# Will this change to a Trainium2 kernel pass its check?

The kernel runs 3 model parts in a row (granite350, mixerl, yuan) on the 8 cores of one Trainium2 chip. It is written with Tile and Bass and kept as a source tree under src/, which a build step joins into one file. The check builds it, runs it in the instruction-level simulator with the race detector on, and compares the outputs with a reference. The source before the change passes.

## The change

~~~diff
--- a/src/granite350/attention.py
+++ b/src/granite350/attention.py
@@ -1,6 +1,7 @@
 from src.common import transpose, warm
 from src.common.types import ACT, BF
 from src.granite350 import keys, probs, query, scores
+from src.results import blank
 def run(S, nc, k):
     m, c, ar, st = k.g, k.consts, k.arena, k.attn
     first, second, empty = keys.turn(S, nc, k, 0, 4)
@@ -35,6 +36,8 @@
     st = k.attn
     S.pe.wait(S.dve, st.max_done[7])
     first, second, empty = keys.turn(S, nc, k, 1, 0)
+    S.pool.wait(S.pe, S.pe.n)
+    blank(S, nc, *k.y.y2)
     turned = [query.turn(S, nc, k, kv, kv, st.rotated) for kv in (2, 3)]
     st.ready[2], st.ready[3] = [first, empty, *turned], [second]
 def flip(S, nc, k, kp):
--- a/src/granite350/order.py
+++ b/src/granite350/order.py
@@ -29,7 +29,7 @@
     def first():
         mixer_fold.scale(S, nc, k)
         S.pool.wait(S.dve, S.dve.n)
-        blank(S, nc, k.y.y0, *k.y.y2)
+        blank(S, nc, k.y.y0)
     with k.beats.section("granite_early") as S:
         mlp.early(S, nc, k, (first, lambda: fold.scale(S, nc, k, 0)))
     ex.pair(g.got[mlp.rows(mlp.EARLY, True), :], g.part[mlp.rows(mlp.EARLY, False), :])
--- a/src/granite350/plan.py
+++ b/src/granite350/plan.py
@@ -30,8 +30,8 @@
         xs=[at(cell, f"xs{e}", [128, 8, 64]) for e, cell in enumerate(("xo", "part"))],
         xr=[ar.place(f"g_xr{e}", [128, 8, 64], BF, RECV + 28736 + 1024 * e) for e in range(2)],
         xT=[at("hT", "xT0", [128, 8, 128]), at("qT", "xT1", [128, 8, 128], at=2048)],
-        got=ar.place("g_got", [128, 1024], BF, RECV + 30784),
-        fr=ar.place("g_fr", [128, 1], F32, RECV + 32832),
+        got=ar.place("g_got", [128, 1024], BF, RECV),
+        fr=ar.place("g_fr", [128, 1], F32, RECV + 30784),
         fo=at("small2", "fo", [128, 1], F32, 448),
         sg=[at("p", f"sg{i}", [128, 512], F32, 2048 * i) for i in range(2)],
         hid=[at("mixN", f"hid{i}", [128, 512], at=1024 * i) for i in range(2)],
--- a/src/mixerl/channels.py
+++ b/src/mixerl/channels.py
@@ -3,7 +3,7 @@
 from src.common.types import ACT, BF, F32
 from src.mixerl import config as C
 from src.yuan import fold as yuan_fold
-NORM_BANKS = (4, 5, 0)
+NORM_BANKS = (4, 5, 4)
 def factors(S, nc, k):
     m, c = k.m, k.consts
     for j in range(C.TILES):
@@ -55,28 +55,26 @@
 def first(S, nc, k):
     m, c, ar = k.m, k.consts, k.arena
     k.hT_ready = {}
-    scaled = [yuan_fold.scale(S, nc, k, i) for i in (2, 3)]
+    scaled = yuan_fold.scale(S, nc, k, 3)
     factors(S, nc, k)
     norm(S, nc, k, C.FIRST)
+    S.dve.wait(S.act, scaled)
+    yuan_fold.add(S, nc, k, 3)
     up(S, nc, k, C.FIRST)
-    S.pe.wait(S.act, k.gelu_done[0])
-    norm(S, nc, k, C.LAST)
-    S.dve.wait(S.act, scaled[1])
-    for i in (2, 3):
-        yuan_fold.add(S, nc, k, i)
     for j in C.FIRST:
         down(S, nc, k, j)
     k.gelu_done = []
-    S.leave(S.pe, m.hT, c.ident, c.zeros, k.stream.tiles["m_up"], *ar.pairs[0:2], *m.hj)
+    S.leave(S.pe, m.hT, c.ident, c.zeros, k.stream.tiles["m_up"], *ar.pairs[0:2], *m.hj[0:2])
     S.leave(S.act, m.hT, m.gc, m.b_up, *ar.pairs[0:2])
-    S.leave(S.dve, m.x2full, m.hT, m.small, *ar.pairs[0:2], *m.hj)
+    S.leave(S.dve, m.x2full, m.hT, m.small, *ar.pairs[0:2], *m.hj[0:2])
     S.leave(S.pool, m.small, c.half)
 def last(S, nc, k):
-    m, ar = k.m, k.arena
-    k.hT_ready = {j: (S.act, 0) for j in C.LAST}
+    m, c, ar = k.m, k.consts, k.arena
+    norm(S, nc, k, C.LAST)
     up(S, nc, k, C.LAST)
     k.gelu_done = []
     nc.scalar.preload_act_table(ACT.Silu)
-    S.leave(S.pe, m.hT, m.gc, k.stream.tiles["m_up"], *ar.pairs[0:2])
+    S.leave(S.pe, m.hT, m.gc, c.ident, k.stream.tiles["m_up"], *ar.pairs[0:3], m.hj[2])
     S.leave(S.act, m.gc, m.b_up, *ar.pairs[0:2])
+    S.leave(S.dve, m.x2full, m.hT, m.small, m.hj[2], ar.pairs[2])
 
--- a/src/mixerl/order.py
+++ b/src/mixerl/order.py
@@ -24,6 +24,7 @@
     yuan_fold.section(k, 1, 2)
     with section("granite_late_down") as S:
         mlp.late_down(S, nc, k)
+    yuan_fold.section(k, 2, 3)
     ex.pair(g.got[mlp.rows(mlp.LATE, True), :], g.part[mlp.rows(mlp.LATE, False), :])
     warm.waiting(k, 6, 12)
     k.stream.batch("y_in6", sent=(m.x2b,))
@@ -32,15 +33,12 @@
     for j in C.FIRST:
         ex.scatter(m.got[j], m.part[j])
     k.stream.batch("y_in7", sent=m.part[0:2])
-    yuan_fold.section(k, 4, 6)
     with section("mixer_last") as S:
         channels.last(S, nc, k)
+    yuan_fold.section(k, 4, 5)
     warm.waiting(k, 7, 8)
-    with section("granite_late_output") as S:
-        mlp.output(S, nc, k, mlp.LATE)
-    for j in C.FIRST:
-        with section(f"mixer_output{j}") as S:
-            output.run(S, nc, k, j)
+    with section("mixer_output") as S:
+        output.first(S, nc, k)
     ex.gather_rows(m.y1[0], m.y1o[0])
     with section("yuan_pad") as S:
         yuan_hidden.pad_weights(S, nc, k)
@@ -48,6 +46,8 @@
     with section("mixer_down2") as S:
         channels.down(S, nc, k, 2)
     ex.scatter(m.got[2], m.part[2])
-    yuan_fold.section(k, 6, 8)
+    yuan_fold.section(k, 5, 8)
+    with section("granite_late_output") as S:
+        mlp.output(S, nc, k, mlp.LATE)
     warm.waiting(k, 7, 20)
 
--- a/src/mixerl/output.py
+++ b/src/mixerl/output.py
@@ -1,8 +1,18 @@
 from src.common import reduce
-def run(S, nc, k, j, bank=6):
+from src.common.types import ALU
+def first(S, nc, k, bank=6):
     m, c, ar = k.m, k.consts, k.arena
-    out = m.y1o[0][:, j, :] if j < 2 else m.y1o[1][:]
-    reduce.run(S, nc, c.ident, ar.bank(bank)[:, 0:128], [m.got[j][:, q, :] for q in range(8)], m.x2[:, j, :], out)
-    S.leave(S.pe, m.got[j], c.ident, ar.pairs[bank // 2])
-    S.leave(S.dve, m.x2, m.y1o[j // 2], ar.pairs[bank // 2])
+    out = ar.bank(bank)[:, 0:256]
+    for j in range(2):
+        for q in range(8):
+            last = nc.tensor.matmul(out[:, 128 * j : 128 * j + 128], lhsT=c.ident[:], rhs=m.got[j][:, q, :], start=j + q == 0, stop=j + q == 8)
+    S.dve.wait(S.pe, S.pe.mark(last))
+    S.dve.mark(nc.vector.tensor_tensor(m.y1o[0][:], out.rearrange("p (j f) -> p j f", j=2), m.x2[:, 0:2, :], op=ALU.add))
+    S.leave(S.pe, *m.got[0:2], c.ident, ar.pairs[bank // 2])
+    S.leave(S.dve, m.x2, m.y1o[0], ar.pairs[bank // 2])
+def last(S, nc, k, bank):
+    m, c, ar = k.m, k.consts, k.arena
+    reduce.run(S, nc, c.ident, ar.bank(bank)[:, 0:128], [m.got[2][:, q, :] for q in range(8)], m.x2[:, 2, :], m.y1o[1][:])
+    S.leave(S.pe, m.got[2], c.ident, ar.pairs[bank // 2])
+    S.leave(S.dve, m.x2, m.y1o[1], ar.pairs[bank // 2])
 
--- a/src/yuan/order.py
+++ b/src/yuan/order.py
@@ -7,7 +7,7 @@
         norm.turn(S, nc, k)
         hidden.run(S, nc, k)
         S.pe.wait(S.dve, k.hid_done[3])
-        mixer_output.run(S, nc, k, 2, bank=0)
+        mixer_output.last(S, nc, k, bank=0)
         for h in range(2):
             hidden.down(S, nc, k, 0, h, first=True)
     ex.gather(y.y0[:], k.g.y0[:])
~~~

## Review

The diff moves g_got from RECV + 30784 to RECV in src/granite350/plan.py and moves the blanking of y2 from src/granite350/order.py into src/granite350/attention.py. Which tiles are placed by offsets from RECV, and which lines use got, y2, blank and y0 over src/?

~~~text
$ grep -rnE 'RECV|blank\(|def blank|\by2\b|\by0\b|g\.got|\.fr\b' src
src/common/arena.py:3:RING, CONST, RECV, WORK = 0, 106496, 110592, 163328
src/common/arena.py:6:    x=2048, y0=2048, hT=2048, rope_a=4096, rope_b=4096, kr=512, v=512, qr=2048, vx=4160, kT=8192, qT=4096, p=4096,
src/results.py:2:def blank(S, nc, *tiles):
src/results.py:12:        start(out=rows, in_=y.y0[:, c - 1, :] if c else g.y0[:])
src/results.py:17:        start(out=dst[:, 128:1024], in_=y.y2[i][:].rearrange("p c f -> p (c f)"))
src/setup.py:2:from src.common.arena import CONST, RECV, Arena, Region
src/setup.py:20:    region = Region(ar, CONST, RECV)
src/setup.py:43:    buffers = [g.kall, g.vall, *g.xr, g.fr, g.got, m.xt, m.ht, m.x2full, *m.got, *m.y1, *y.got, y.y0, *y.y2]
src/granite350/mlp.py:11:    small, fr = k.g.small, k.g.fr
src/granite350/mlp.py:108:        k.y0_ready.append((line, line.settle(eng.tensor_tensor(m.y0[own, half], m.got[own, half], m.x1[own, half], op=ALU.add))))
src/granite350/mlp.py:109:        S.leave(line, m.y0, m.got, m.x1)
src/granite350/order.py:26:    for out, src in ((g.xr[0], g.xs[0]), (g.xr[1], g.xs[1]), (g.fr, g.fo)):
src/granite350/order.py:32:        blank(S, nc, k.y.y0, *k.y.y2)
src/granite350/order.py:35:    ex.pair(g.got[mlp.rows(mlp.EARLY, True), :], g.part[mlp.rows(mlp.EARLY, False), :])
src/granite350/plan.py:2:from src.common.arena import RECV
src/granite350/plan.py:10:        y0=at("y0", "y0", [128, 1024]),
src/granite350/plan.py:19:        kTp=ar.place("g_kTp", [128, 4, 6, 128], BF, RECV + 36928),
src/granite350/plan.py:31:        xr=[ar.place(f"g_xr{e}", [128, 8, 64], BF, RECV + 28736 + 1024 * e) for e in range(2)],
src/granite350/plan.py:33:        got=ar.place("g_got", [128, 1024], BF, RECV + 30784),
src/granite350/plan.py:34:        fr=ar.place("g_fr", [128, 1], F32, RECV + 32832),
src/granite350/plan.py:40:        kall=ar.place("g_kall", [128, 8, 256], BF, RECV),
src/granite350/plan.py:41:        vall=ar.place("g_vall", [128, 8, 256], BF, RECV + 4096),
src/mixerl/hand.py:8:    norms.layernorm(S, nc, m.hn[0:EARLY, :], g.y0[0:EARLY, :], m.small[0:EARLY, 0:16], C.EPS, c.half[0:EARLY, :], k.y0_ready)
src/mixerl/hand.py:9:    S.leave(S.dve, g.y0, m.hn, m.small)
src/mixerl/order.py:15:    ex.send(m.xt[:], g.y0[0:EARLY, :], **own)
src/mixerl/order.py:20:    k.stream.batch("m_down", sent=(m.hn, g.y0))
src/mixerl/order.py:27:    ex.pair(g.got[mlp.rows(mlp.LATE, True), :], g.part[mlp.rows(mlp.LATE, False), :])
src/mixerl/plan.py:2:from src.common.arena import RECV
src/mixerl/plan.py:8:        return ar.place("m_" + name, shape, BF, RECV + at)
src/yuan/order.py:13:    ex.gather(y.y0[:], k.g.y0[:])
src/yuan/order.py:24:        ex.gather(y.y2[i][:], y.out[i][:])
src/yuan/plan.py:2:from src.common.arena import RECV
src/yuan/plan.py:9:        return ar.place("y_" + name, shape, BF, RECV + at)
src/yuan/plan.py:23:        y0=recv(36928, "y0all", [128, 7, 1024]),
src/yuan/plan.py:24:        y2=[recv(2048 * i, f"y2all{i}", [128, 7, 128]) for i in range(4)],
~~~

The list, of the source before the change, shows g_got at RECV + 30784, kall at RECV, vall at RECV + 4096 and y2 at RECV + 2048 * i, each [128, 7, 128]; the diff puts g_got at RECV, so after it got and y2[0] share bytes. What does blank write, and what in src/results.py (named by the diff's import) needs those writes?

~~~text
$ cat -n src/results.py | sed -n '1,20p'
1	from src.yuan.config import UNITS
2	def blank(S, nc, *tiles):
3	    for t in tiles:
4	        S.pool.mark(nc.gpsimd.memset(t[:], 0.0))
5	        S.leave(S.pool, t)
6	def store(k, outs):
7	    g, m, y, start = k.g, k.m, k.y, k.nc.sync.dma_start
8	    for j in range(2):
9	        start(out=_rows(outs[1], j), in_=m.y1[0][:, :, j, :])
10	    for c in range(8):
11	        rows = outs[0].rearrange("(p c) d -> c p d", c=8)[c]
12	        start(out=rows, in_=y.y0[:, c - 1, :] if c else g.y0[:])
13	    start(out=_rows(outs[1], 2), in_=m.y1[1][:])
14	    for i, (t, h) in enumerate(UNITS):
15	        dst = outs[2][128 * t : 128 * t + 128, 1024 * h : 1024 * h + 1024]
16	        start(out=dst[:, 0:128], in_=y.out[i][:])
17	        start(out=dst[:, 128:1024], in_=y.y2[i][:].rearrange("p c f -> p (c f)"))
18	def _rows(out, j):
19	    return out[128 * j : 128 * j + 128, :].rearrange("p (c f) -> p c f", c=8)
~~~

blank zeroes each tile on the Pool engine and leaves it, and store reads y2[i] whole by DMA at lines 14-17, on whichever cores run it. After the move, what other Granite tiles lie over RECV to RECV + 2048, in src/granite350/plan.py from the diff?

~~~text
$ cat -n src/granite350/plan.py | sed -n '1,56p'
1	from types import SimpleNamespace
2	from src.common.arena import RECV
3	from src.common.types import BF, F32
4	ORDER = "(h p k) -> p h k"
5	def tensors(ar):
6	    def at(cell, name, shape, dtype=BF, at=0):
7	        return ar.cell(cell, "g_" + name, shape, dtype, at)
8	    return SimpleNamespace(
9	        x=at("x", "x", [128, 1024]),
10	        y0=at("y0", "y0", [128, 1024]),
11	        hT=at("hT", "hT", [128, 8, 128]),
12	        rope_a=at("rope_a", "rope_a", [128, 1024], F32),
13	        rope_b=at("rope_b", "rope_b", [128, 1024], F32),
14	        kr=at("kr", "kr", [128, 256]),
15	        v=at("v", "v", [128, 256]),
16	        qr=at("qr", "qr", [128, 1024]),
17	        vx=at("vx", "vx", [128, 8, 4, 65]),
18	        kT=at("kT", "kT", [128, 4, 8, 128]),
19	        kTp=ar.place("g_kTp", [128, 4, 6, 128], BF, RECV + 36928),
20	        qT=at("qT", "qT", [128, 4, 8, 4, 16]),
21	        p=[at("p", f"p{i}", [128, 512], at=1024 * i) for i in range(4)],
22	        mixT=at("mixT", "mixT", [128, 2, 4, 128]),
23	        mixN=at("mixN", "mixN", [128, 2, 4, 2, 64]),
24	        small=at("small", "small", [128, 64], F32),
25	        mrow=at("small", "mrow", [128, 16], at=256),
26	        junk0=at("mixT", "junk0", [128, 1024]),
27	        x1=at("rope_a", "x1", [128, 1024], F32),
28	        hidT=at("rope_b", "hidT", [128, 4, 4, 128]),
29	        x1b=at("qr", "x1b", [128, 1024]),
30	        xs=[at(cell, f"xs{e}", [128, 8, 64]) for e, cell in enumerate(("xo", "part"))],
31	        xr=[ar.place(f"g_xr{e}", [128, 8, 64], BF, RECV + 28736 + 1024 * e) for e in range(2)],
32	        xT=[at("hT", "xT0", [128, 8, 128]), at("qT", "xT1", [128, 8, 128], at=2048)],
33	        got=ar.place("g_got", [128, 1024], BF, RECV + 30784),
34	        fr=ar.place("g_fr", [128, 1], F32, RECV + 32832),
35	        fo=at("small2", "fo", [128, 1], F32, 448),
36	        sg=[at("p", f"sg{i}", [128, 512], F32, 2048 * i) for i in range(2)],
37	        hid=[at("mixN", f"hid{i}", [128, 512], at=1024 * i) for i in range(2)],
38	        junk=at("qT", "junk", [128, 1024]),
39	        part=at("xs", "part", [128, 1024]),
40	        kall=ar.place("g_kall", [128, 8, 256], BF, RECV),
41	        vall=ar.place("g_vall", [128, 8, 256], BF, RECV + 4096),
42	    )
43	def tile(x, t):
44	    return x.rearrange("p (h c k) -> p h k c", h=2, k=4)[:, t // 4, t % 4, :]
45	def loads(stream, w):
46	    def rows(name, h, cols=slice(0, 1024)):
47	        return w[name].rearrange("(h p k) n -> p h k n", h=2, k=4)[:, h, :, cols]
48	    def narrow(name):
49	        part = (w[name].rearrange("(h p k) n -> p h (k n)", h=2, k=4), lambda t: t[:].rearrange("p (h k) n -> p h (k n)", h=2))
50	        stream.add(name, [128, 8, 256], [part])
51	    def queries(n):
52	        parts = [(rows("w_q", h, slice(512 * n, 512 * n + 512)), lambda t, h=h: t[:, 4 * h : 4 * h + 4, :]) for h in range(2)]
53	        stream.add(f"w_q{n}", [128, 8, 512], parts)
54	    narrow("w_k")
55	    queries(0)
56	    narrow("w_v")
~~~

src/results.py lines 14-17 read y2[i] whole, and the earlier grep placed y2 in src/yuan/plan.py line 24. Which other tiles of Yuan lie at the start of RECV or near RECV + 30784 in that file?

~~~text
$ cat -n src/yuan/plan.py | sed -n '1,45p'
1	from types import SimpleNamespace
2	from src.common.arena import RECV
3	from src.common.types import BF, F32
4	from src.yuan import config as C
5	def tensors(ar):
6	    def at(cell, name, shape, dtype=BF, at=0):
7	        return ar.cell(cell, "y_" + name, shape, dtype, at)
8	    def recv(at, name, shape):
9	        return ar.place("y_" + name, shape, BF, RECV + at)
10	    return SimpleNamespace(
11	        yT=at("rope_b", "yT", [128, 8, 256]),
12	        rt=at("qr", "rt", [128, 2, 128], F32),
13	        rb=at("qr", "rb", [128, 256], F32, 1024),
14	        junk=[at("xs", "junk0", [128, 1024]), at("xo", "junk1", [128, 1024])],
15	        hid=at("vx", "hid", [128, 6, 256]),
16	        tg=[at("mixT", f"tg{i}", [128, 256], F32, 1024 * i) for i in range(2)],
17	        tu=[at("mixN", f"tu{i}", [128, 256], F32, 1024 * i) for i in range(2)],
18	        sg=[at("x", f"sg{i}", [128, 256], F32, 1024 * i) for i in range(2)],
19	        part=[at("kT", f"part{i}", [128, 1024], at=2048 * i) for i in range(4)],
20	        out=[at("vx", f"out{i}", [128, 128], at=3072 + 256 * i) for i in range(4)],
21	        small=at("small", "small", [128, 8], F32),
22	        got=[recv(28736 + 2048 * i, f"got{i}", [128, 8, 128]) for i in range(4)],
23	        y0=recv(36928, "y0all", [128, 7, 1024]),
24	        y2=[recv(2048 * i, f"y2all{i}", [128, 7, 128]) for i in range(4)],
25	    )
26	def loads_in(stream, w, blocks):
27	    for i in blocks:
28	        parts = []
29	        for half in range(2):
30	            for q, name in enumerate(("w_gate", "w_up")):
31	                row = C.HALF * half + 128 * i
32	                parts.append((w[name][row : row + 128, :], lambda t, n=2 * half + q: t[:, n, :]))
33	        stream.add(f"y_in{i}", [128, 4, C.OWN], parts)
34	def loads_down(stream, w):
35	    for i in range(3):
36	        parts = []
37	        for q in range(2):
38	            a, n = C.HID[2 * i + q]
39	            parts.append((w["w_down"][a : a + n, :], lambda t, q=q, n=n: t[0:n, q, :]))
40	        stream.add(f"y_down{i}", [128, 2, C.DIM], parts, slot=(11, 12, 10)[i])
~~~

Granite's plan puts kall over RECV to RECV + 4096 and vall up to RECV + 8192; Yuan's y2 sits at 2048 * i with 1792 bytes each, thus g_got (2048 bytes) covers y2[0]. Which order and exchanges surround got, in src/granite350/order.py from the diff?

~~~text
$ cat -n src/granite350/order.py | sed -n '1,45p'
1	from src.granite350 import attention, front, mixout, mlp, query
2	from src.mixerl import fold as mixer_fold
3	from src.results import blank
4	from src.yuan import fold
5	def run(k):
6	    nc, g, c, ex = k.nc, k.g, k.consts, k.ex
7	    gains = [(eng, c.gains[i], k.sems[n], list(c.gain_loads(2 * i, 2 * i + 2))) for i, (eng, n) in enumerate(((nc.scalar, "gains"), (nc.sync, "late")))]
8	    rows = (nc.sync, c.raw, k.sems["rows"], list(c.row_loads()))
9	    own = [(nc.sync, tile, k.sems[n], [(tile[:], src[:].unsqueeze(0).broadcast_to((128, 128)))]) for n, (tile, src) in k.rows.items()]
10	    rows_to_all = dict(repeat="R (j i) f -> S (i R) j f", sizes={"i": 16})
11	    k.pid_sp = nc.sync.partition_id()
12	    x, cos, sin = (front.own_rows(k, n, t) for n, t in (("x", g.x), ("cos", k.cos), ("sin", k.sin)))
13	    k.stream.batch(gains[0], x, "w_k", cos, sin, "w_v")
14	    with k.beats.section("granite_consts") as S:
15	        front.constants(S, nc, k)
16	    k.attn = query.State()
17	    with k.beats.section("granite_front") as S:
18	        front.run(S, nc, k)
19	        query.run(S, nc, k)
20	    for out, src in ((g.kall, g.kr), (g.vall, g.v)):
21	        ex.send(out[:], src[:], **rows_to_all)
22	    k.stream.batch("w_o1", gains[1], rows, *own, "w_down1", sent=(g.kr, g.v))
23	    with k.beats.section("granite_own") as S:
24	        attention.run(S, nc, k)
25	        mixout.run(S, nc, k)
26	    for out, src in ((g.xr[0], g.xs[0]), (g.xr[1], g.xs[1]), (g.fr, g.fo)):
27	        ex.pair(out[:], src[:])
28	    k.stream.batch("y_in3", sent=(*g.xs, g.fo))
29	    def first():
30	        mixer_fold.scale(S, nc, k)
31	        S.pool.wait(S.dve, S.dve.n)
32	        blank(S, nc, k.y.y0, *k.y.y2)
33	    with k.beats.section("granite_early") as S:
34	        mlp.early(S, nc, k, (first, lambda: fold.scale(S, nc, k, 0)))
35	    ex.pair(g.got[mlp.rows(mlp.EARLY, True), :], g.part[mlp.rows(mlp.EARLY, False), :])
36	    with k.beats.section("granite_late_gate") as S:
37	        mlp.late_gate(S, nc, k)
38	    fold.section(k, 0, 1, scaled=True)
~~~

The moved blank lies at line 40 of the changed src/granite350/attention.py, after keys.turn and a wait of Pool on PE. Which engines read kall, and which waits stand ahead of the moved blank?

~~~text
$ cat -n src/granite350/attention.py | sed -n '1,70p'
1	from src.common import transpose, warm
2	from src.common.types import ACT, BF
3	from src.granite350 import keys, probs, query, scores
4	def run(S, nc, k):
5	    m, c, ar, st = k.g, k.consts, k.arena, k.attn
6	    first, second, empty = keys.turn(S, nc, k, 0, 4)
7	    st.ready[0], st.ready[1] = [first], [second]
8	    warm.keep(S, nc, k, 6, 6)
9	    st.vx_ready = keys.values(S, nc, k)
10	    for t, zeros in zip(scores.ORDER, (0, 5, 3, 4)):
11	        scores.unit(S, nc, k, 0, t)
12	        warm.keep(S, nc, k, 6, zeros)
13	    S.pe.wait(*empty)
14	    scores.rows(S, nc, k, 0)
15	    nothing = lambda: None
16	    for kv in range(4):
17	        u = [lambda t=t: scores.unit(S, nc, k, kv + 1, t) for t in scores.ORDER]
18	        rows = lambda: scores.rows(S, nc, k, kv + 1)
19	        between = [
20	            [nothing, u[0], u[1], lambda: (u[2](), u[3]()), lambda: project(S, nc, k), rows],
21	            [nothing, nothing, lambda: turn(S, nc, k), u[0], u[1], lambda: (u[2](), u[3](), rows())],
22	            [nothing, u[0], u[1], u[2], u[3], rows],
23	            [nothing, lambda: flip(S, nc, k, 0), nothing, nothing, nothing, nothing],
24	        ][kv]
25	        probs.head(S, nc, k, kv, between)
26	    nc.scalar.preload_act_table(ACT.Silu)
27	    S.leave(S.pe, m.hT, k.stream.tiles["w_q1"], m.kall, m.kT, m.kTp, m.qT, m.mrow, m.vx, m.qr, m.mixN, c.ident, c.zeros, *m.p)
28	    S.leave(S.act, m.kT, m.qT, *m.p)
29	    S.leave(S.dve, m.kT, m.kTp, m.qT, m.mrow, m.mixN, m.mixT, m.small, m.rope_a, m.rope_b, k.cos, k.sin)
30	    S.leave(S.pool, m.kT, m.kTp, m.qr, m.rope_a, m.rope_b)
31	def project(S, nc, k):
32	    st = k.attn
33	    st.bank_free[1], st.rotated = query.second(S, nc, k, 7)
34	def turn(S, nc, k):
35	    st = k.attn
36	    S.pe.wait(S.dve, st.max_done[7])
37	    first, second, empty = keys.turn(S, nc, k, 1, 0)
38	    turned = [query.turn(S, nc, k, kv, kv, st.rotated) for kv in (2, 3)]
39	    st.ready[2], st.ready[3] = [first, empty, *turned], [second]
40	def flip(S, nc, k, kp):
41	    m, c, st = k.g, k.consts, k.attn
42	    S.pe.wait(S.dve, st.max_done[15])
43	    S.pe.wait(S.dve, st.normed[2 * kp + 1])
44	    marks = []
45	    for half, (line, copy) in enumerate(((S.act, nc.scalar.copy), (S.dve, nc.vector.tensor_copy))):
46	        bank = k.arena.bank(2 * kp + half).bitcast(BF)
47	        srcs = [m.mixN[:, kp, t].rearrange("p a e -> p (a e)") for t in (2 * half, 2 * half + 1)]
48	        line.wait(S.pe, transpose.blocks(S, nc, c.ident, [bank[:, 0:128], bank[:, 128:256]], srcs))
49	        src = bank[:, 0:256].rearrange("p (j g i) -> p g j i", j=4, g=4)
50	        out = m.mixT[:, kp].rearrange("p g (j i) -> p g j i", j=8)[:, :, 4 * half : 4 * half + 4, :]
51	        marks.append((line, line.mark(copy(out, src))))
52	    st.mix_ready[kp] = marks
~~~

Granite's plan places kall and vall at the start of RECV, where the earlier blank now writes; the moved g_got lies over kall. Which lines over src/ use kall, vall and LATE rows, and where are the definitions of pair and gather?

~~~text
$ grep -rnE 'kall|vall|\.pair\(|def (pair|gather|gather_rows|scatter|send|own|_)|ex\.gather|y1o|EARLY|LATE|m\.got|hj\b|x2full|NORM_BANKS' src
src/common/section.py:2:    def __init__(self, eng, sem):
src/common/section.py:16:    def __init__(self, tc, sems, name):
src/common/section.py:20:    def __enter__(self):
src/common/section.py:24:    def __exit__(self, *exc):
src/common/section.py:33:    def __init__(self, tc):
src/common/arena.py:10:    def __init__(self, nc, stack):
src/common/arena.py:32:    def __init__(self, arena, start, end):
src/common/arena.py:34:    def __call__(self, name, shape, dtype, size):
src/common/stream.py:5:    def __init__(self, arena, tc):
src/common/stream.py:28:    def _upto(self, last):
src/common/consts.py:4:    def __init__(self, region, big):
src/common/exchange.py:5:    def __init__(self, tc, stack, buffers, count):
src/common/exchange.py:8:    def send(self, out, src, **pattern):
src/common/exchange.py:12:    def gather_rows(self, out, src):
src/common/exchange.py:16:    def scatter(self, out, src):
src/common/exchange.py:18:    def pair(self, out, src):
src/common/exchange.py:25:    def gather(self, out, src):
src/common/exchange.py:36:    def _next(self):
src/common/exchange.py:39:def _flat(ap, dims):
src/results.py:18:def _rows(out, j):
src/setup.py:43:    buffers = [g.kall, g.vall, *g.xr, g.fr, g.got, m.xt, m.ht, m.x2full, *m.got, *m.y1, *y.got, y.y0, *y.y2]
src/granite350/query.py:6:    def __init__(self):
src/granite350/config.py:7:EARLY = 48
src/granite350/probs.py:20:def _scores(S, nc, k, kv, pack):
src/granite350/probs.py:36:def _values(S, nc, k, kv, i):
src/granite350/probs.py:48:def _normalize(S, nc, k, kv):
src/granite350/mlp.py:5:EARLY, LATE = 0, 1
src/granite350/mlp.py:13:    for e in (EARLY, LATE):
src/granite350/mlp.py:75:    marks = products(S, nc, k, EARLY, "w_gate", ready)
src/granite350/mlp.py:77:    gated = gate(S, nc, k, EARLY, marks)
src/granite350/mlp.py:79:    hid = up(S, nc, k, EARLY, products(S, nc, k, EARLY, "w_up"), gated)
src/granite350/mlp.py:80:    ready = [flip(S, nc, k, EARLY, n, hid[n], line, copy) for n, (line, copy) in enumerate(((S.act, nc.scalar.copy), (S.dve, nc.vector.tensor_copy)))]
src/granite350/mlp.py:82:        evacuate(S, nc, k, EARLY, n, down(S, nc, k, EARLY, n, ready))
src/granite350/mlp.py:87:    gate(S, nc, k, LATE, products(S, nc, k, LATE, "w_gate"))
src/granite350/mlp.py:90:    hid = up(S, nc, k, LATE, products(S, nc, k, LATE, "w_up"), (0, 0))
src/granite350/mlp.py:92:        flip(S, nc, k, LATE, n, hid[n], S.act, nc.scalar.copy)
src/granite350/mlp.py:99:        evacuate(S, nc, k, LATE, n, down(S, nc, k, LATE, n))
src/granite350/mlp.py:108:        k.y0_ready.append((line, line.settle(eng.tensor_tensor(m.y0[own, half], m.got[own, half], m.x1[own, half], op=ALU.add))))
src/granite350/mlp.py:109:        S.leave(line, m.y0, m.got, m.x1)
src/granite350/order.py:20:    for out, src in ((g.kall, g.kr), (g.vall, g.v)):
(88 lines in all)
~~~

The listing did not show the bodies of pair and gather, only their def lines in src/common/exchange.py; mlp.output reads got at src/granite350/mlp.py line 108. Open: is y2 filled by gather on each core?

~~~text
$ cat -n src/common/exchange.py | sed -n '1,50p'
1	from concourse import mybir
2	from concourse.replica_groups import get_cc_xor_peer_info
3	from src.common.types import ALL, I32
4	class Exchange:
5	    def __init__(self, tc, stack, buffers, count):
6	        self.tc, self.k = tc, 0
7	        self.cc = stack.enter_context(tc.collective(replica_groups=ALL, shared_outs=[b[:] for b in buffers], sems=count))
8	    def send(self, out, src, **pattern):
9	        sem = self._next()
10	        inc = self.cc.remote_dma_broadcast_einops(out, src, remote_sem=sem, **pattern)
11	        self.cc.wait_inc(sem, inc, acquire=[out])
12	    def gather_rows(self, out, src):
13	        src = src[:].bitcast(I32)
14	        out, src = (_flat(t, n) for t, n in ((out[:].bitcast(I32), 2), (src, 1)))
15	        self.send(out, src, repeat="R p f -> S p R f")
16	    def scatter(self, out, src):
17	        self.send(out[:], _flat(src[:], 1), rearrange="R p (S f) -> S p R f")
18	    def pair(self, out, src):
19	        sem = self._next()
20	        out, src = (_flat(t, 1) for t in (out, src))
21	        for arm in self.tc.SwitchCoreId([mybir.EngineType.Pool], n=128):
22	            peer = get_cc_xor_peer_info(arm.logical % 128, 1)
23	            self.cc.remote_dma(out.bitcast(I32), src.bitcast(I32), remote_sem=sem, pid=peer.peer_pid, routing_id=peer.peer_routing_id, dma_engine_mask=peer.peer_dma_mask)
24	        self.cc.wait_inc(sem, bin(peer.peer_dma_mask).count("1"), acquire=[out])
25	    def gather(self, out, src):
26	        sem = self._next()
27	        for arm in self.tc.SwitchCoreId([mybir.EngineType.Pool], n=128):
28	            core = arm.logical % 128
29	            rank = core % 8
30	            if rank:
31	                peer = get_cc_xor_peer_info(core, rank)
32	                self.cc.remote_dma(out[:, rank - 1, :], src, remote_sem=sem, pid=peer.peer_pid, routing_id=peer.peer_routing_id, dma_engine_mask=peer.peer_dma_mask)
33	            else:
34	                masks = [get_cc_xor_peer_info(core + r, r).peer_dma_mask for r in range(1, 8)]
35	                self.cc.wait_inc(sem, sum(bin(m).count("1") for m in masks), acquire=[out])
36	    def _next(self):
37	        self.k += 1
38	        return self.cc.sems[self.k - 1]
39	def _flat(ap, dims):
40	    names = "abcd"[: len(ap.shape) - 1]
41	    kept, merged = names[: dims - 1], names[dims - 1 :]
42	    return ap.rearrange(f"p {' '.join(names)} -> p {' '.join(kept)} ({' '.join(merged)})") if len(merged) > 1 else ap
~~~

In src/common/exchange.py lines 25-35 the gather fills rank 0; other ranks send, so their y2[0] keeps what was last written, now pair's got over blank's zeros, and src/results.py line 17 reads it. Does the library check reads for bytes that another tensor has written?

~~~text
$ grep -rnE 'another tensor|different tensor|other tensor|stale|clobber|uninitiali[sz]ed|owned by|last writer|last_writer|wrong tensor|poison' lib/concourse
(library or docs, not printed)
~~~

The library hits name check_uninitialized_reads in lib/concourse/timeline_sim.py lines 176 and 287 but did not show whether it tracks the writing tensor. What do the doc pages say of reading bytes through one tensor that another tensor wrote last, and of a PSUM start over a whole bank?

~~~text
$ grep -rnE '[Uu]ninit|unwritten|another tensor|other tensor|alias|overlap.*(tensor|alloc)|start=True|start flag|zero region|pending|has_written' docs
(library or docs, not printed)
~~~

On PSUM, docs/trainium-docs/memories/02-psum.md has a TRN2 matmul with start=True clear the has_written bits, not the data, of its output's 2 KiB bank on the 32-partition quadrants it writes; in src/mixerl/output.py both halves lie in one bank on the same partitions, so the second half's first matmul overwrites. Ownership of reads was not shown: does lib/ hold a read check by tensor?

~~~text
$ grep -rnE 'check_uninitialized_reads|[Uu]ninitialized (read|SBUF|memory)|overlapping (write|tensor|alloc)|overwritten by|belongs to|starts_as_poison|invalidat.*(alias|tensor|overlap)|reads? .*(never written|not written)' lib/concourse
(library or docs, not printed)
~~~

The lib listing shows check_uninitialized_reads at lib/concourse/bass_interp_rust.pyi lines 453 and 1131 but not its rule, which stays open. Do Mixer tiles, through recv or place, lie over y2's or got's bytes in src/mixerl, and which exchanges and sections stand between LATE's pair and output?

~~~text
$ grep -rnE 'recv\(|place\(|section\(|ex\.|mlp\.|batch\(|NORM_BANKS|hT_ready|output\.' src/mixerl
src/mixerl/order.py:11:    with section("mixer_hand") as S:
src/mixerl/order.py:12:        mlp.output(S, nc, k, mlp.EARLY)
src/mixerl/order.py:14:    ex.send(m.ht[:], m.hn[0:EARLY, :], **own)
src/mixerl/order.py:15:    ex.send(m.xt[:], g.y0[0:EARLY, :], **own)
src/mixerl/order.py:16:    with section("granite_late_up") as S:
src/mixerl/order.py:17:        mlp.late_up(S, nc, k)
src/mixerl/order.py:20:    k.stream.batch("m_down", sent=(m.hn, g.y0))
src/mixerl/order.py:21:    with section("mixer_tokens") as S:
src/mixerl/order.py:23:    ex.gather_rows(m.x2full, m.x2b)
src/mixerl/order.py:24:    yuan_fold.section(k, 1, 2)
src/mixerl/order.py:25:    with section("granite_late_down") as S:
src/mixerl/order.py:26:        mlp.late_down(S, nc, k)
src/mixerl/order.py:27:    ex.pair(g.got[mlp.rows(mlp.LATE, True), :], g.part[mlp.rows(mlp.LATE, False), :])
src/mixerl/order.py:29:    k.stream.batch("y_in6", sent=(m.x2b,))
src/mixerl/order.py:30:    with section("mixer_channels") as S:
src/mixerl/order.py:33:        ex.scatter(m.got[j], m.part[j])
src/mixerl/order.py:34:    k.stream.batch("y_in7", sent=m.part[0:2])
src/mixerl/order.py:35:    yuan_fold.section(k, 4, 6)
src/mixerl/order.py:36:    with section("mixer_last") as S:
src/mixerl/order.py:39:    with section("granite_late_output") as S:
src/mixerl/order.py:40:        mlp.output(S, nc, k, mlp.LATE)
src/mixerl/order.py:42:        with section(f"mixer_output{j}") as S:
src/mixerl/order.py:43:            output.run(S, nc, k, j)
src/mixerl/order.py:44:    ex.gather_rows(m.y1[0], m.y1o[0])
src/mixerl/order.py:45:    with section("yuan_pad") as S:
src/mixerl/order.py:47:    k.stream.batch("y_down2", sent=m.y1o[0:1])
src/mixerl/order.py:48:    with section("mixer_down2") as S:
src/mixerl/order.py:50:    ex.scatter(m.got[2], m.part[2])
src/mixerl/order.py:51:    yuan_fold.section(k, 6, 8)
src/mixerl/plan.py:7:    def recv(at, name, shape):
src/mixerl/plan.py:8:        return ar.place("m_" + name, shape, BF, RECV + at)
src/mixerl/plan.py:22:        xt=recv(8192, "xt", [128, 3, 128]),
src/mixerl/plan.py:23:        ht=recv(8960, "ht", [128, 3, 128]),
src/mixerl/plan.py:24:        x2full=recv(9728, "x2full", [128, 8, 420]),
src/mixerl/plan.py:25:        got=[recv(16448 + 2048 * j, f"got{j}", [128, 8, 128]) for j in range(3)],
src/mixerl/plan.py:26:        y1=[recv(22592, "y1a", [128, 8, 2, 128]), recv(26688, "y1b", [128, 8, 128])],
src/mixerl/channels.py:6:NORM_BANKS = (4, 5, 0)
src/mixerl/channels.py:23:        out = ar.bank(NORM_BANKS[j]).bitcast(BF)
src/mixerl/channels.py:28:        k.hT_ready[j] = (line, line.mark(copy(m.hT[:, :, 128 * j : 128 * j + 128], out.rearrange("p (i t) -> p i t", i=8))))
src/mixerl/channels.py:33:        S.pe.wait(*k.hT_ready[j])
(42 lines in all)
~~~

Mixer's receive tiles start at RECV + 8192, outside y2 and got, and scatters, folds and sections stand between LATE's pair and its output. The read checker's rule stayed unseen, so it is weighed as open. Does the check refuse store's read of y2[0] on ranks that receive no gather?

## Verdict

1. The change moves g_got to RECV (2048 bytes) and blanks y2 earlier, in attention.turn. y2[0] is placed at RECV with 1792 bytes (src/yuan/plan.py:24), so g_got covers it.
2. Before, got lay at RECV + 30784. Mixer's tiles begin at RECV + 8192 (src/mixerl/plan.py:22), so blank's zeros in y2 survived on ranks without a gather.
3. Now blank runs on Pool before both pairs into got (src/granite350/order.py:35, src/mixerl/order.py:27). These overwrite y2[0].
4. gather fills y2 only at rank 0 (src/common/exchange.py:30-35). The other ranks get nothing, yet src/results.py:17 reads y2[i] whole with no branch on rank. There y2[0] holds g_got's bytes. kall and vall had already covered y2's bytes, so the blanking likely exists because a read needs the tensor's own write. This weighs most; a bad read is likely, though the checker's rule was not seen.
5. Early blank against kall: Pool waits for PE after keys.turn. vall's reader was not opened, so that hazard is open.
6. The matmul group in output.first is sound: on TRN2 its one start=True clears the has_written bits of the bank on the quadrants written (docs/trainium-docs/memories/02-psum.md), and both halves lie in that bank on the same partitions, so the second half's first matmul overwrites.
7. Open: the order of rank 0's late got read against y2[0]'s gather, NORM_BANKS against warm banks, and stream slots after the moved folds. Each weighs less.

Forecast: bad read.

## The check

~~~text
tile_stack_granite350_mixerl_yuan.py: 42 modules, 1434 lines
E   concourse.bass_interp.WorkerFailure: Worker process crashed during simulation: 3 (exit code 1), 4 (exit code 1), 5 (exit code 1), 7 (exit code 1), 8 (exit code 1)
E   Worker 3 raised RuntimeError: Attempt to read data for sbuf tensor timed_kernel/y_y2all0_186 (id: 99) accessed memory that's potentially conflicting with
E     - timed_kernel/g_got_124 (debug: Some(OpDebugInfo(OpDebugInfoData { op_name: None, tensorizer_id: None, filename: Some("tile_stack_granite350_mixerl_yuan.py"), lineno: Some(56), bass_funcname: Some("common_arena__Arena.place"), kernel_name: Some("test_tile_stack_granite350_mixerl_yuan:timed_kernel"), 
E    [len(self.mem_ids) = 144]
E   caused by RuntimeError: in instruction I-3424: OpDebugInfo(OpDebugInfoData { op_name: None, tensorizer_id: None, filename: Some("tile_stack_granite350_mixerl_yuan.py"), lineno: Some(26), bass_funcname: Some("results__store"), kernel_name: Some("test_tile_stack_granite350_mixerl_yuan:timed_kernel"), 
E   (The other workers' errors are in this exception's `raised`, and on stderr.)
1 failed
~~~

## Finding the cause

The message names a read of y_y2all0 in results__store conflicting with g_got, which confirms the shared bytes at RECV. Does check.log show the same pair of tensors for the other crashed workers, or further failures of another kind?

~~~text
$ grep -rnE 'Attempt to read|potentially conflicting|g_got|y_y2all|RaceCondition|SemaphoreRace|uninitialized|Worker [0-9] raised|mismatch|bass_funcname.*results' check.log
17:RuntimeError: in instruction I-3424: OpDebugInfo(OpDebugInfoData { op_name: None, tensorizer_id: None, filename: Some("tile_stack_granite350_mixerl_yuan.py"), lineno: Some(26), bass_funcname: Some("results__store"), kernel_name: Some("test_tile_stack_granite350_mixerl_yuan:timed_ke
33:RuntimeError: Attempt to read data for sbuf tensor timed_kernel/y_y2all0_186 (id: 99) accessed memory that's potentially conflicting with
37:RuntimeError: in instruction I-3424: OpDebugInfo(OpDebugInfoData { op_name: None, tensorizer_id: None, filename: Some("tile_stack_granite350_mixerl_yuan.py"), lineno: Some(26), bass_funcname: Some("results__store"), kernel_name: Some("test_tile_stack_granite350_mixerl_yuan:timed_ke
53:RuntimeError: Attempt to read data for sbuf tensor timed_kernel/y_y2all0_186 (id: 99) accessed memory that's potentially conflicting with
57:RuntimeError: in instruction I-3424: OpDebugInfo(OpDebugInfoData { op_name: None, tensorizer_id: None, filename: Some("tile_stack_granite350_mixerl_yuan.py"), lineno: Some(26), bass_funcname: Some("results__store"), kernel_name: Some("test_tile_stack_granite350_mixerl_yuan:timed_ke
73:RuntimeError: Attempt to read data for sbuf tensor timed_kernel/y_y2all0_186 (id: 99) accessed memory that's potentially conflicting with
77:RuntimeError: in instruction I-3424: OpDebugInfo(OpDebugInfoData { op_name: None, tensorizer_id: None, filename: Some("tile_stack_granite350_mixerl_yuan.py"), lineno: Some(26), bass_funcname: Some("results__store"), kernel_name: Some("test_tile_stack_granite350_mixerl_yuan:timed_ke
93:RuntimeError: Attempt to read data for sbuf tensor timed_kernel/y_y2all0_186 (id: 99) accessed memory that's potentially conflicting with
97:RuntimeError: in instruction I-3424: OpDebugInfo(OpDebugInfoData { op_name: None, tensorizer_id: None, filename: Some("tile_stack_granite350_mixerl_yuan.py"), lineno: Some(26), bass_funcname: Some("results__store"), kernel_name: Some("test_tile_stack_granite350_mixerl_yuan:timed_ke
113:RuntimeError: Attempt to read data for sbuf tensor timed_kernel/y_y2all0_186 (id: 99) accessed memory that's potentially conflicting with
130:E   Worker 3 raised RuntimeError: Attempt to read data for sbuf tensor timed_kernel/y_y2all0_186 (id: 99) accessed memory that's potentially conflicting with
131:E     - timed_kernel/g_got_124 (debug: Some(OpDebugInfo(OpDebugInfoData { op_name: None, tensorizer_id: None, filename: Some("tile_stack_granite350_mixerl_yuan.py"), lineno: Some(56), bass_funcname: Some("common_arena__Arena.place"), kernel_name: Some("test_tile_stack_granite350_m
[cut]
~~~

check.log shows y_y2all0 read in each printed read error, and g_got as the other tensor in worker 3's, and the matched lines show no race. Which engines read got in src/granite350/mlp.py, around line 108, so that a new blank of y2[0] after them can be ordered?

~~~text
$ cat -n src/granite350/mlp.py | sed -n '66,112p'
66	    S.dve.wait(S.pe, mark)
67	    S.dve.mark(nc.vector.scalar_tensor_tensor(m.x1[own, half], bank[own, :], C.RESIDUAL, m.x1[own, half], op0=ALU.mult, op1=ALU.add))
68	def early(S, nc, k, fills):
69	    m, ar = k.g, k.arena
70	    ready = [S.dve.mark(nc.vector.tensor_copy(m.xT[0][:, 4 * h : 4 * h + 4, 64:128], m.xr[0][:, 4 * h : 4 * h + 4, :])) for h in range(2)]
71	    fills[0]()
72	    factors(S, nc, k)
73	    S.act.mark(nc.scalar.copy(m.xT[1][:, :, 0:64], m.xr[1][:]))
74	    S.leave(S.act, m.xT[1], m.xr[1])
75	    marks = products(S, nc, k, EARLY, "w_gate", ready)
76	    S.act.wait(S.dve, k.factors_ready)
77	    gated = gate(S, nc, k, EARLY, marks)
78	    fills[1]()
79	    hid = up(S, nc, k, EARLY, products(S, nc, k, EARLY, "w_up"), gated)
80	    ready = [flip(S, nc, k, EARLY, n, hid[n], line, copy) for n, (line, copy) in enumerate(((S.act, nc.scalar.copy), (S.dve, nc.vector.tensor_copy)))]
81	    for n in range(2):
82	        evacuate(S, nc, k, EARLY, n, down(S, nc, k, EARLY, n, ready))
83	    S.leave(S.pe, m.hidT, *m.hid, k.consts.ident, *[k.stream.tiles[f"w_down{h}"] for h in range(2)], *ar.pairs)
84	    S.leave(S.dve, m.xT[0], m.xr[0], m.x1, m.hidT, *m.hid, *m.sg, m.small, *ar.pairs)
85	    S.leave(S.act, m.part, m.hidT, m.small, *ar.pairs)
86	def late_gate(S, nc, k):
87	    gate(S, nc, k, LATE, products(S, nc, k, LATE, "w_gate"))
88	def late_up(S, nc, k):
89	    m, ar = k.g, k.arena
90	    hid = up(S, nc, k, LATE, products(S, nc, k, LATE, "w_up"), (0, 0))
91	    for n in range(2):
92	        flip(S, nc, k, LATE, n, hid[n], S.act, nc.scalar.copy)
93	    S.leave(S.pe, *m.hid, k.consts.ident, ar.pairs[2])
94	    S.leave(S.dve, *m.hid, *m.sg, m.small, ar.pairs[1])
95	    S.leave(S.act, m.hidT, ar.pairs[2])
96	def late_down(S, nc, k):
97	    m, ar = k.g, k.arena
98	    for n in range(2):
99	        evacuate(S, nc, k, LATE, n, down(S, nc, k, LATE, n))
100	    S.leave(S.pe, m.hidT, *[k.stream.tiles[f"w_down{h}"] for h in range(2)], ar.pairs[3])
101	    S.leave(S.act, m.part, ar.pairs[3])
102	    S.leave(S.dve, m.x1, ar.pairs[3])
103	def output(S, nc, k, e):
104	    m, own = k.g, rows(e, True)
105	    k.y0_ready = []
106	    for n, (line, eng) in enumerate(((S.dve, nc.vector), (S.pool, nc.gpsimd))):
107	        half = slice(512 * n, 512 * n + 512)
108	        k.y0_ready.append((line, line.settle(eng.tensor_tensor(m.y0[own, half], m.got[own, half], m.x1[own, half], op=ALU.add))))
109	        S.leave(line, m.y0, m.got, m.x1)
~~~

One cure is to blank y2[0] after the last read of got, another to keep got off y2[0]; for the first, the order of Yuan's exchanges matters. What stands between the late output and the gathers of y2 in src/yuan/order.py, named in the diff?

~~~text
$ cat -n src/yuan/order.py | sed -n '1,40p'
1	from src.mixerl import output as mixer_output
2	from src.yuan import config as C
3	from src.yuan import hidden, norm, output
4	def run(k):
5	    nc, m, y, ex, section = k.nc, k.m, k.y, k.ex, k.beats.section
6	    with section("yuan_hidden") as S:
7	        norm.turn(S, nc, k)
8	        hidden.run(S, nc, k)
9	        S.pe.wait(S.dve, k.hid_done[3])
10	        mixer_output.last(S, nc, k, bank=0)
11	        for h in range(2):
12	            hidden.down(S, nc, k, 0, h, first=True)
13	    ex.gather(y.y0[:], k.g.y0[:])
14	    for i, (t, h) in enumerate(C.UNITS):
15	        if t:
16	            with section(f"yuan_down{h}") as S:
17	                hidden.down(S, nc, k, t, h)
18	        ex.scatter(y.got[i], y.part[i])
19	        if i == 1:
20	            ex.gather_rows(m.y1[1], m.y1o[1])
21	    for i in range(len(C.UNITS)):
22	        with section(f"yuan_output{i}") as S:
23	            output.run(S, nc, k, i)
24	        ex.gather(y.y2[i][:], y.out[i][:])
~~~

S.leave, S.pool.wait, mark and settle decide how a blank of y2[0] would be ordered after got's readers. What do these do in src/common/section.py, which the grep listed?

~~~text
$ cat -n src/common/section.py | sed -n '1,60p'
1	class Line:
2	    def __init__(self, eng, sem):
3	        self.eng, self.sem, self.n, self.met = eng, sem, 0, {}
4	    def mark(self, inst):
5	        inst.then_inc(self.sem, 1)
6	        self.n += 1
7	        return self.n
8	    def settle(self, inst):
9	        self.wait(self, self.mark(inst))
10	        return self.n
11	    def wait(self, line, n):
12	        if n > self.met.get(line, 0):
13	            self.eng.wait_ge(line.sem, n)
14	            self.met[line] = n
15	class Section:
16	    def __init__(self, tc, sems, name):
17	        self.tc, self.name, self.done = tc, name, {}
18	        nc = tc.nc
19	        self.pe, self.act, self.dve, self.pool = (Line(e, s) for e, s in zip((nc.tensor, nc.scalar, nc.vector, nc.gpsimd), sems))
20	    def __enter__(self):
21	        self.body = self.tc.tile_critical(name=self.name, done=self.done)
22	        self.body.__enter__()
23	        return self
24	    def __exit__(self, *exc):
25	        for line in (self.pe, self.act, self.dve, self.pool):
26	            if line.n:
27	                self.done.setdefault((line.sem, line.n), [])
28	        return self.body.__exit__(*exc)
29	    def leave(self, line, *tensors):
30	        if line.n:
31	            self.done.setdefault((line.sem, line.n), []).extend(t[:] for t in tensors)
32	class Beats:
33	    def __init__(self, tc):
34	        self.tc, self.k = tc, 0
35	        self.sets = [[tc.alloc_semaphore(f"{e}{i}") for e in ("pe", "act", "dve", "pool")] for i in range(2)]
36	    def section(self, name):
37	        self.k += 1
38	        return Section(self.tc, self.sets[self.k % 2], name)
~~~

Section.leave ties a tile to its line's count; mlp.output reads got on DVE and Pool, each settled at line 108; the Yuan scatter at src/yuan/order.py line 18 precedes gather of y2 at line 24. Where in src/mixerl/order.py could a late blank go, and which names are imported there?

~~~text
$ cat -n src/mixerl/order.py | sed -n '1,56p'
1	from src.common import warm
2	from src.granite350 import mlp
3	from src.granite350.config import EARLY
4	from src.mixerl import channels, hand, output, tokens
5	from src.mixerl import config as C
6	from src.yuan import fold as yuan_fold
7	from src.yuan import hidden as yuan_hidden
8	def run(k):
9	    nc, g, m, ex, section = k.nc, k.g, k.m, k.ex, k.beats.section
10	    own = dict(rearrange="R (j i) (S f) -> S (i R) j f", sizes={"i": 16})
11	    with section("mixer_hand") as S:
12	        mlp.output(S, nc, k, mlp.EARLY)
13	        hand.run(S, nc, k)
14	    ex.send(m.ht[:], m.hn[0:EARLY, :], **own)
15	    ex.send(m.xt[:], g.y0[0:EARLY, :], **own)
16	    with section("granite_late_up") as S:
17	        mlp.late_up(S, nc, k)
18	        S.pool.mark(nc.gpsimd.tensor_copy(k.consts.ident32[:], k.consts.ident[:]))
19	        S.leave(S.pool, k.consts.ident, k.consts.ident32)
20	    k.stream.batch("m_down", sent=(m.hn, g.y0))
21	    with section("mixer_tokens") as S:
22	        tokens.run(S, nc, k)
23	    ex.gather_rows(m.x2full, m.x2b)
24	    yuan_fold.section(k, 1, 2)
25	    with section("granite_late_down") as S:
26	        mlp.late_down(S, nc, k)
27	    yuan_fold.section(k, 2, 3)
28	    ex.pair(g.got[mlp.rows(mlp.LATE, True), :], g.part[mlp.rows(mlp.LATE, False), :])
29	    warm.waiting(k, 6, 12)
30	    k.stream.batch("y_in6", sent=(m.x2b,))
31	    with section("mixer_channels") as S:
32	        channels.first(S, nc, k)
33	    for j in C.FIRST:
34	        ex.scatter(m.got[j], m.part[j])
35	    k.stream.batch("y_in7", sent=m.part[0:2])
36	    with section("mixer_last") as S:
37	        channels.last(S, nc, k)
38	    yuan_fold.section(k, 4, 5)
39	    warm.waiting(k, 7, 8)
40	    with section("mixer_output") as S:
41	        output.first(S, nc, k)
42	    ex.gather_rows(m.y1[0], m.y1o[0])
43	    with section("yuan_pad") as S:
44	        yuan_hidden.pad_weights(S, nc, k)
45	    k.stream.batch("y_down2", sent=m.y1o[0:1])
46	    with section("mixer_down2") as S:
47	        channels.down(S, nc, k, 2)
48	    ex.scatter(m.got[2], m.part[2])
49	    yuan_fold.section(k, 5, 8)
50	    with section("granite_late_output") as S:
51	        mlp.output(S, nc, k, mlp.LATE)
52	    warm.waiting(k, 7, 20)
~~~

Lines 50-51 of src/mixerl/order.py show the section that reads the late got on DVE and Pool; blank is not imported in that file, and Yuan's scatter comes later. Does blanking y2[0] there, after both readers of got, remove the bad read, with y2[1:] still blanked early?

The check stops results.store (src/results.py:17) as it reads y_y2all0 and finds bytes last written through g_got. The change moved g_got to RECV in src/granite350/plan.py:33, where y2[0] lies (src/yuan/plan.py:24). y2[0] is blanked in attention.turn, then the two pairs into got (src/granite350/order.py:35, src/mixerl/order.py:28) overwrite it. Only rank 0's branch in src/common/exchange.py:30-35 receives the gather, so the other ranks store y2[0] with got's bytes in it. The cure blanks y2[0] after mlp.output's late reads of got: Pool first waits for the DVE half, then for its own memset, so that this precedes Yuan's scatter, on which the peers' y.out likely depends before they gather into rank 0.

~~~diff
--- a/src/granite350/attention.py
+++ b/src/granite350/attention.py
@@ -37,7 +37,7 @@
     S.pe.wait(S.dve, st.max_done[7])
     first, second, empty = keys.turn(S, nc, k, 1, 0)
     S.pool.wait(S.pe, S.pe.n)
-    blank(S, nc, *k.y.y2)
+    blank(S, nc, *k.y.y2[1:])
     turned = [query.turn(S, nc, k, kv, kv, st.rotated) for kv in (2, 3)]
     st.ready[2], st.ready[3] = [first, empty, *turned], [second]
 def flip(S, nc, k, kp):
--- a/src/mixerl/order.py
+++ b/src/mixerl/order.py
@@ -1,6 +1,7 @@
 from src.common import warm
 from src.granite350 import mlp
 from src.granite350.config import EARLY
+from src.results import blank
 from src.mixerl import channels, hand, output, tokens
 from src.mixerl import config as C
 from src.yuan import fold as yuan_fold
@@ -49,5 +50,8 @@
     yuan_fold.section(k, 5, 8)
     with section("granite_late_output") as S:
         mlp.output(S, nc, k, mlp.LATE)
+        S.pool.wait(S.dve, S.dve.n)
+        blank(S, nc, k.y.y2[0])
+        S.pool.wait(S.pool, S.pool.n)
     warm.waiting(k, 7, 20)
 
~~~

The kernel should pass: each rank's y2[0] is last written through y_y2all0, by the late blank or by the gather. The remaining risk is a race between the late memset and a peer's gather into rank 0, likely closed by Pool's own wait before the Yuan scatter.

~~~text
tile_stack_granite350_mixerl_yuan.py: 42 modules, 1438 lines
Relative error of output 0 in the simulator: 1.542e-03
Relative error of output 1 in the simulator: 3.785e-03
Relative error of output 2 in the simulator: 4.892e-03
1 passed
~~~

The fix was run again with one part left out at a time (lines of the changed kernel):
- src/granite350/attention.py:40: not needed, the check passes without it.
- src/mixerl/order.py:4: needed; without it: E   NameError: name 'blank' is not defined
- src/mixerl/order.py:52: needed; without it: E   concourse.bass_interp.WorkerFailure: Worker process crashed during simulation: 3 (exit code 1), 4 (exit code 1), 5 (exit code 1), 6 (exit code 1), 8 (exit code 1)

What is left of the fix, which passes:

~~~diff
--- a/src/mixerl/order.py
+++ b/src/mixerl/order.py
@@ -1,6 +1,7 @@
 from src.common import warm
 from src.granite350 import mlp
 from src.granite350.config import EARLY
+from src.results import blank
 from src.mixerl import channels, hand, output, tokens
 from src.mixerl import config as C
 from src.yuan import fold as yuan_fold
@@ -49,5 +50,8 @@
     yuan_fold.section(k, 5, 8)
     with section("granite_late_output") as S:
         mlp.output(S, nc, k, mlp.LATE)
+        S.pool.wait(S.dve, S.dve.n)
+        blank(S, nc, k.y.y2[0])
+        S.pool.wait(S.pool, S.pool.n)
     warm.waiting(k, 7, 20)
 
~~~

## Why

The change places g_got at RECV (src/granite350/plan.py), on the bytes of y2[0] (src/yuan/plan.py:24), and attention.turn blanks y2 before both pairs write got. In src/common/exchange.py:25-35 only rank 0 receives what gather sends, yet src/results.py:17 stores y2[0] with no branch on rank. The check reported that read of y_y2all0 as potentially conflicting with g_got. Blanking y2[0] after mlp.output's late reads of got passed; without that block workers crashed again, the error text not printed. Its memset and two waits were left out together, so neither wait is isolated; keeping the early blank of y2[0] also passed. In the check's run, storing y2[0] failed where writes through g_got to its bytes followed its last blank on ranks without a gather, and in the passing runs it held where none followed.

Read before the verdict: src/results.py:1-20, src/granite350/plan.py:1-56, src/yuan/plan.py:1-45, src/granite350/order.py:1-45, src/granite350/attention.py:1-70, src/common/exchange.py:1-50.
